# Will this change to a Trainium2 kernel pass its check?

The kernel runs 3 model parts in a row (pythia1b, helium, granmoe) on the 8 cores of one Trainium2 chip. It is written with Tile and Bass and kept as a source tree under src/, which a build step joins into one file. The check builds it, runs it in the instruction-level simulator with the race detector on, and compares the outputs with a reference. The source before the change passes.

## The change

~~~diff
--- a/src/common/rows.py
+++ b/src/common/rows.py
@@ -1,19 +1,21 @@
 from src.common import evacuate, transpose
 from src.common.names import P
 Q = 96
-def turn(k, s, own, rows, which, *marks):
+def turn(k, s, own, which, rows, out, *marks):
     nc, n = k.nc, len(which)
     bank = k.banks.next(s)
     pairs = [(bank.b[0:Q, P * (n * t + i):P * (n * t + i + 1)], own[j][:, Q * t:Q * (t + 1)]) for t in range(2) for i, j in enumerate(which)]
     done = transpose.into(k, bank, pairs, P, *marks)
-    out = rows[:, :, 0, P * which[0]:P * (which[-1] + 1)]
-    there = evacuate.copy(k, nc.vector, bank, done, out, bank.b[0:Q, 0:2 * P * n].rearrange("p (t f) -> p t f", t=2))
+    src = bank.b[0:Q, 0:2 * P * n].rearrange("p (t j f) -> p t j f" if len(out.shape) == 4 else "p (t f) -> p t f", t=2, f=out.shape[-1])
+    there = evacuate.copy(k, nc.vector, bank, done, out, src)
     s.frees(done, *(own[j] for j in which))
     s.frees(there, rows)
 def send(k, dst, src, cols=slice(0, 256)):
     k.x.send_home(dst[:, :, :, :], lambda r: [(dst[:, t, r, cols], src[:, t, 0, cols]) for t in range(2)])
+def send_tiles(k, rows):
+    k.x.send_home(rows[:], lambda r: [(rows[:, t, j, r], rows[:, t, j, 0]) for t in range(2) for j in range(2)])
 def store(k, engines, stores):
     for _ in k.x.at_home(*engines):
         for queue, rows, out in stores:
-            queue.dma_start(out=out.rearrange("(t p) n -> p t n", p=Q), in_=rows.rearrange("p t r f -> p t (r f)"))
+            queue.dma_start(out=out.rearrange("(t p) n -> p t n", p=Q), in_=rows)
 
--- a/src/helium/down.py
+++ b/src/helium/down.py
@@ -1,18 +1,19 @@
 from src.common import evacuate, matmul
-from src.common.names import P
+from src.common.names import ALU, P
+from src.common.order import wait
 from src.helium.config import FF, LAST, ROWS
 def tile(k, s, d):
     nc, p = k.nc, k.he
     bank = k.banks.next(s)
     pairs = [(p.w_down[f // 2][0:n, f % 2, d * P:(d + 1) * P], p.hid[f][0:n]) for f, n in enumerate(FF)]
-    done = matmul.group(k, bank, bank.f[:, 0:ROWS], pairs)
+    done = ready = matmul.group(k, bank, bank.f[:, 0:ROWS], pairs)
     if d < 8:
-        first = evacuate.copy(k, nc.scalar, bank, done, p.last[:, d, :], bank.f[:, LAST])
-        s.frees(first, p.last)
-        there = evacuate.copy(k, nc.vector, bank, first, p.part[:, d, :], bank.f[:, 0:ROWS])
-    else:
-        there = evacuate.copy(k, nc.scalar if d % 2 else nc.vector, bank, done, p.part[:, d, :], bank.f[:, 0:ROWS])
-    s.frees(there, p.part)
+        ready = evacuate.copy(k, nc.scalar, bank, done, p.last[:, d, :], bank.f[:, LAST])
+        s.frees(ready, p.last)
+    row, part = k.py.y[d % 2], p.part[d // 8]
+    wait(nc.vector, ready)
+    bank.free = k.dve.up(nc.vector.scalar_tensor_tensor(out=part[:, d % 8, :], in0=row[:, d // 2, :], scalar=0.125, in1=bank.f[:, 0:ROWS], op0=ALU.mult, op1=ALU.add))
+    s.frees(bank.free, part, row)
     return done
 def tiles(k, s, which):
     p = k.he
--- a/src/helium/fold.py
+++ b/src/helium/fold.py
@@ -1,13 +1,11 @@
 from src.common import evacuate, fold
 from src.helium.config import ROWS
-from src.pythia1b.config import LATE
 def tile(k, s, j):
     p = k.he
     bank = k.banks.next(s)
-    res = k.py.own[LATE][j]
-    done = fold.parts(k, bank, bank.f[:, 0:ROWS], [p.recv[:, r, j, :] for r in range(8)])
-    there = evacuate.add_tensor(k, bank, done, p.own[j][:], bank.f[:, 0:ROWS], res[:])
-    s.frees(done, p.recv)
-    s.frees(there, p.own[j], res)
+    done = fold.parts(k, bank, bank.f[:, 0:ROWS], [p.recv[j][:, r, :] for r in range(8)])
+    there = evacuate.copy(k, k.nc.vector, bank, done, p.own[j][:], bank.f[:, 0:ROWS])
+    s.frees(done, p.recv[j])
+    s.frees(there, p.own[j])
     return there
 
--- a/src/helium/plan.py
+++ b/src/helium/plan.py
@@ -15,10 +15,10 @@
         self.sums = a("small", 11008, "h_sums", [P, ROWS], BF, (8, 8))
         self.h = [a("part", 6144 + 3072 * j, f"h{j}", [P, 8, ROWS], BF, (8, 8)) for j in range(2)]
         self.hid = [a("hid", 384 * f, f"h_hid{f}", [P, ROWS], BF, (8, 9)) for f in range(len(FF))]
-        self.part = a("part", 6144, "h_part", [P, 16, ROWS], BF, (9, 10))
-        self.recv = a("late", 0, "h_recv", [P, 8, 2, ROWS], BF, (9, 11))
+        self.part = [a("part", 6144 + 3072 * j, f"h_part{j}", [P, 8, ROWS], BF, (9, 10)) for j in range(2)]
+        self.recv = [a("late", 3072 * j, f"h_recv{j}", [P, 8, ROWS], BF, (9, 11)) for j in range(2)]
         self.last = a("small", 11520, "last_part", [P, 8, 24], BF, (9, 10))
         self.last_recv = a("small", 0, "last_recv", [P, 8, 8, 24], BF, (0, 10))
         self.own = [a("small", 7680 + 384 * j, f"h_own{j}", [P, ROWS], BF, (10, 11)) for j in range(2)]
-        self.rows = a("mlp", 8192, "h_rows", [96, 2, 8, 256], BF, (10, 11))
+        self.rows = a("mlp", 8192, "h_rows", [96, 2, 2, 8, P], BF, (10, 11))
 
--- a/src/schedule.py
+++ b/src/schedule.py
@@ -16,10 +16,10 @@
     k = Kernel(tc, ins, outs)
     setup.place(k)
     k.py, k.he, k.gr = PythiaPlan(k), HeliumPlan(k), GranmoePlan(k)
-    targets = [*k.py.recv[LATE], *k.py.recv[EARLY], *k.py.y, k.he.last_recv, k.he.recv, k.gr.recv, k.he.rows, k.py.rows[EARLY]]
+    targets = [*k.py.recv[LATE], *k.py.recv[EARLY], *k.py.y, k.he.last_recv, *k.he.recv, k.gr.recv, k.he.rows, k.py.rows[EARLY]]
     with tc.manual_schedule():
         k.nc.gpsimd.memset(k.gr.recv[:], 0.0)
-        k.x = Exchange(k, [t[:] for t in targets] + [k.py.late_rows[:, :, :, :]], 16)
+        k.x = Exchange(k, [t[:] for t in targets] + [k.py.late_rows[:, :, :, :]], 17)
         first_rows(k)
         attention_and_late_rows(k)
         late_exchange(k)
@@ -80,7 +80,7 @@
         wait(k.nc.sync, k.mark["hid", EARLY, 6])
         k.stream.run(s, helium_load.gate_up(k, 1))
         up.tiles(k, s, EARLY, (7,))
-        rows.turn(k, s, p.own[LATE], p.rows[LATE], (0, 1))
+        rows.turn(k, s, p.own[LATE], (0, 1), p.rows[LATE], p.rows[LATE][:, :, 0])
     rows.send(k, p.late_rows, p.rows[LATE])
 def helium(k):
     with Section(k) as s:
@@ -105,39 +105,41 @@
         down.tiles(k, s, EARLY, EVEN[5:6])
         helium_down.tiles(k, s, range(8))
     k.x.send(k.he.last_recv[:], k.he.last[:], repeat="R p d t -> S p R d t")
+    k.x.scatter_parts(k.he.recv[0][:], k.he.part[0][:])
     with Section(k) as s:
         helium_down.tiles(k, s, range(8, 16))
         output.zeros(k, s)
-    k.x.send(k.he.recv[:], k.he.part[:], rearrange="R p (S a) t -> S p R a t")
+    k.x.scatter_parts(k.he.recv[1][:], k.he.part[1][:])
 def granmoe(k):
     p, he = k.py, k.he
     with Section(k) as s:
         down.tiles(k, s, EARLY, EVEN[6:])
     out = k.outs[0]
-    rows.store(k, [ENG.SP], [(k.nc.sync, p.rows[LATE][:], out[192:384, 0:256]), (k.nc.sync, p.late_rows[:, :, 1:8], out[192:384, 256:])])
+    rows.store(k, [ENG.SP], [(k.nc.sync, p.rows[LATE][:, :, 0], out[192:384, 0:256]),
+                            (k.nc.sync, p.late_rows[:, :, 1:8].rearrange("p t r f -> p t (r f)"), out[192:384, 256:])])
     with Section(k) as s:
         keys.pairs(k, s, range(12))
-        down.tiles(k, s, EARLY, ODD[:6])
+        down.tiles(k, s, EARLY, ODD[:5])
         folded = [helium_fold.tile(k, s, j) for j in range(2)]
-        wait(k.nc.gpsimd, folded[0])
+        wait(k.nc.gpsimd, folded[1])
         h, squared = granmoe_norm.rows(k, s)
-        down.tiles(k, s, EARLY, ODD[6:7])
+        down.tiles(k, s, EARLY, ODD[5:6])
         root = granmoe_norm.root(k, s, squared)
         there = granmoe_project.emit(k, s, h, root)
-        rows.turn(k, s, he.own, he.rows, (0, 1), *folded)
+        rows.turn(k, s, he.own, (0, 1), he.rows, he.rows[:, :, :, 0], *folded)
+        down.tiles(k, s, EARLY, ODD[6:7])
+    k.x.scatter_parts(p.recv[EARLY][0][:], p.part[EARLY][0][:])
+    rows.send_tiles(k, he.rows)
+    with Section(k) as s:
+        new, _ = granmoe_project.turn(k, s, there)
         down.tiles(k, s, EARLY, ODD[7:8])
-    k.x.scatter_parts(p.recv[EARLY][0][:], p.part[EARLY][0][:])
     k.x.scatter_parts(p.recv[EARLY][1][:], p.part[EARLY][1][:])
-    rows.send(k, he.rows, he.rows)
     with Section(k) as s:
-        new, marks = granmoe_project.turn(k, s, there)
-        warm.fill(k, s, 5)
-        wait(k.nc.tensor, *marks)
         there = granmoe_scores.emit(k, s)
         folded = fold.tile(k, s, EARLY, 0)
         warm.fill(k, s, 10)
         there = granmoe_mix.turn(k, s, there)
-        rows.turn(k, s, p.own[EARLY], p.rows[EARLY], (0,), folded)
+        rows.turn(k, s, p.own[EARLY], (0,), p.rows[EARLY], p.rows[EARLY][:, :, 0, 0:128], folded)
     rows.send(k, p.rows[EARLY], p.rows[EARLY], slice(0, 128))
     with Section(k) as s:
         there = granmoe_mix.values(k, s, there, new)
@@ -148,11 +150,12 @@
     p = k.py
     with Section(k) as s:
         folded = fold.tile(k, s, EARLY, 1)
-        rows.turn(k, s, p.own[EARLY], p.rows[EARLY], (1,), folded)
+        rows.turn(k, s, p.own[EARLY], (1,), p.rows[EARLY], p.rows[EARLY][:, :, 0, 128:256], folded)
     rows.send(k, p.rows[EARLY], p.rows[EARLY], slice(128, 256))
     with Section(k) as s:
         warm.fill(k, s, 16)
         output.finish(k, s)
     k.nc.scalar.dma_start(out=k.outs[2][:, :], in_=k.gr.rows[:])
-    rows.store(k, [ENG.SP], [(k.nc.sync, k.he.rows[:], k.outs[1][:, :]), (k.nc.sync, p.rows[EARLY][:], k.outs[0][0:192, :])])
+    rows.store(k, [ENG.SP], [(k.nc.sync, k.he.rows[:].rearrange("p t j r f -> p t (j r f)"), k.outs[1][:, :]),
+                            (k.nc.sync, p.rows[EARLY][:].rearrange("p t r f -> p t (r f)"), k.outs[0][0:192, :])])
 
~~~

## Review

The diff raises the Exchange count from 16 to 17 in src/schedule.py and reorders the sends around granmoe. What is the order of sections, sends and waits in lines 1 to 80 of that file before the change?

~~~text
$ cat -n src/schedule.py | sed -n '1,80p'
1	from src.common import rows, setup, warm
2	from src.common.exchange import Exchange
3	from src.common.kernel import Kernel
4	from src.common.names import ACT, ENG
5	from src.common.order import Section, wait
6	from src.granmoe import keys, load as granmoe_load, mix as granmoe_mix, norm as granmoe_norm, output, project as granmoe_project
7	from src.granmoe import rotation, scores as granmoe_scores
8	from src.granmoe.plan import Plan as GranmoePlan
9	from src.helium import down as helium_down, fold as helium_fold, gate, load as helium_load, norm as helium_norm
10	from src.helium.plan import Plan as HeliumPlan
11	from src.pythia1b import down, fold, load, mix, norm, project, scores, tables, up
12	from src.pythia1b.config import EARLY, LATE
13	from src.pythia1b.plan import Plan as PythiaPlan
14	EVEN, ODD = range(0, 16, 2), range(1, 16, 2)
15	def run(tc, ins, outs):
16	    k = Kernel(tc, ins, outs)
17	    setup.place(k)
18	    k.py, k.he, k.gr = PythiaPlan(k), HeliumPlan(k), GranmoePlan(k)
19	    targets = [*k.py.recv[LATE], *k.py.recv[EARLY], *k.py.y, k.he.last_recv, k.he.recv, k.gr.recv, k.he.rows, k.py.rows[EARLY]]
20	    with tc.manual_schedule():
21	        k.nc.gpsimd.memset(k.gr.recv[:], 0.0)
22	        k.x = Exchange(k, [t[:] for t in targets] + [k.py.late_rows[:, :, :, :]], 16)
23	        first_rows(k)
24	        attention_and_late_rows(k)
25	        late_exchange(k)
26	        helium(k)
27	        granmoe(k)
28	        ends(k)
29	        k.x.close()
30	    k.arena.close()
31	def first_rows(k):
32	    weights = load.weights(k)
33	    setup.early(k)
34	    with Section(k) as s:
35	        load.rows(k, s)
36	        k.nc.scalar.preload_act_table(ACT.Sqrt)
37	        k.stream.batch(s, k.small[0], k.vectors[0].loads(), k.nc.scalar)
38	        k.stream.batch(s, k.small[1], k.vectors[1].loads(), k.nc.sync)
39	        k.stream.run(s, weights[:8])
40	        k.stream.batch(s, k.small[5], load.angles(k) + granmoe_load.angles(k), k.nc.sync)
41	        k.stream.run(s, weights[8:])
42	        norm.emit(k, s)
43	    load.residual(k)
44	    project.emit(k)
45	    rotation.emit(k)
46	def attention_and_late_rows(k):
47	    p = k.py
48	    with Section(k) as s:
49	        k.stream.run(s, helium_load.gate_up(k, 0))
50	        scores.emit(k, s)
51	        up.tiles(k, s, LATE, (0, 1, 2))
52	        mix.turn(k, s, LATE)
53	        up.tiles(k, s, LATE, (3,))
54	        mix.values(k, s, LATE)
55	        up.tiles(k, s, LATE, (4,))
56	        mix.turn(k, s, EARLY)
57	        up.tiles(k, s, LATE, (5,))
58	        mix.values(k, s, EARLY)
59	        up.tiles(k, s, LATE, (6, 7))
60	        s.frees(k.mark["scores"], p.q, p.k)
61	    with Section(k) as s:
62	        tables.residual(k, s)
63	    for j, which in enumerate((EVEN, ODD)):
64	        with Section(k) as s:
65	            down.tiles(k, s, LATE, which)
66	        k.x.scatter_parts(p.recv[LATE][j][:], p.part[LATE][j][:])
67	def late_exchange(k):
68	    p = k.py
69	    with Section(k) as s:
70	        up.tiles(k, s, EARLY, (0,))
71	        wait(k.nc.vector, k.mark["hid", EARLY, 0])
72	        fold.tile_on_dve(k, s, LATE, 0)
73	        up.tiles(k, s, EARLY, (1, 2, 3, 4))
74	    k.x.gather_tiles(p.y[0][:], p.own[LATE][0][:])
75	    with Section(k) as s:
76	        fold.tile(k, s, LATE, 1)
77	    k.x.gather_tiles(p.y[1][:], p.own[LATE][1][:])
78	    with Section(k) as s:
79	        up.tiles(k, s, EARLY, (5, 6))
80	        wait(k.nc.sync, k.mark["hid", EARLY, 6])
~~~

Lines 1 to 80 of src/schedule.py showed the order up to late_exchange, with p.y filled by two gather_tiles sends at 74 and 77, but not granmoe. What stands in helium, granmoe and ends from line 80 on?

~~~text
$ cat -n src/schedule.py | sed -n '80,159p'
80	        wait(k.nc.sync, k.mark["hid", EARLY, 6])
81	        k.stream.run(s, helium_load.gate_up(k, 1))
82	        up.tiles(k, s, EARLY, (7,))
83	        rows.turn(k, s, p.own[LATE], p.rows[LATE], (0, 1))
84	    rows.send(k, p.late_rows, p.rows[LATE])
85	def helium(k):
86	    with Section(k) as s:
87	        k.nc.scalar.preload_act_table(ACT.Sqrt)
88	        gains = helium_norm.gains(k, s)
89	        down.tiles(k, s, EARLY, EVEN[:5], k.nc.scalar)
90	        total = helium_norm.squares(k, s)
91	        first = [gate.first_products(k, s, gains), *(gate.products(k, s, f) for f in (1, 2))]
92	        root = helium_norm.root(k, s, total)
93	        for f, made in enumerate(first):
94	            gate.finish(k, s, f, *made, root)
95	        gate.tiles(k, s, (3,), root)
96	    with Section(k) as s:
97	        gate.tiles(k, s, (4, 5, 6), root)
98	        keys.pad(k, s)
99	        k.stream.run(s, helium_load.down(k))
100	        k.stream.run(s, granmoe_load.output(k))
101	        k.stream.run(s, granmoe_load.cache(k, "k"))
102	        k.stream.run(s, granmoe_load.projections(k))
103	        k.stream.run(s, granmoe_load.cache(k, "v"))
104	    with Section(k) as s:
105	        down.tiles(k, s, EARLY, EVEN[5:6])
106	        helium_down.tiles(k, s, range(8))
107	    k.x.send(k.he.last_recv[:], k.he.last[:], repeat="R p d t -> S p R d t")
108	    with Section(k) as s:
109	        helium_down.tiles(k, s, range(8, 16))
110	        output.zeros(k, s)
111	    k.x.send(k.he.recv[:], k.he.part[:], rearrange="R p (S a) t -> S p R a t")
112	def granmoe(k):
113	    p, he = k.py, k.he
114	    with Section(k) as s:
115	        down.tiles(k, s, EARLY, EVEN[6:])
116	    out = k.outs[0]
117	    rows.store(k, [ENG.SP], [(k.nc.sync, p.rows[LATE][:], out[192:384, 0:256]), (k.nc.sync, p.late_rows[:, :, 1:8], out[192:384, 256:])])
118	    with Section(k) as s:
119	        keys.pairs(k, s, range(12))
120	        down.tiles(k, s, EARLY, ODD[:6])
121	        folded = [helium_fold.tile(k, s, j) for j in range(2)]
122	        wait(k.nc.gpsimd, folded[0])
123	        h, squared = granmoe_norm.rows(k, s)
124	        down.tiles(k, s, EARLY, ODD[6:7])
125	        root = granmoe_norm.root(k, s, squared)
126	        there = granmoe_project.emit(k, s, h, root)
127	        rows.turn(k, s, he.own, he.rows, (0, 1), *folded)
128	        down.tiles(k, s, EARLY, ODD[7:8])
129	    k.x.scatter_parts(p.recv[EARLY][0][:], p.part[EARLY][0][:])
130	    k.x.scatter_parts(p.recv[EARLY][1][:], p.part[EARLY][1][:])
131	    rows.send(k, he.rows, he.rows)
132	    with Section(k) as s:
133	        new, marks = granmoe_project.turn(k, s, there)
134	        warm.fill(k, s, 5)
135	        wait(k.nc.tensor, *marks)
136	        there = granmoe_scores.emit(k, s)
137	        folded = fold.tile(k, s, EARLY, 0)
138	        warm.fill(k, s, 10)
139	        there = granmoe_mix.turn(k, s, there)
140	        rows.turn(k, s, p.own[EARLY], p.rows[EARLY], (0,), folded)
141	    rows.send(k, p.rows[EARLY], p.rows[EARLY], slice(0, 128))
142	    with Section(k) as s:
143	        there = granmoe_mix.values(k, s, there, new)
144	        warm.fill(k, s, 5)
145	        output.project(k, s, there)
146	    output.send(k)
147	def ends(k):
148	    p = k.py
149	    with Section(k) as s:
150	        folded = fold.tile(k, s, EARLY, 1)
151	        rows.turn(k, s, p.own[EARLY], p.rows[EARLY], (1,), folded)
152	    rows.send(k, p.rows[EARLY], p.rows[EARLY], slice(128, 256))
153	    with Section(k) as s:
154	        warm.fill(k, s, 16)
155	        output.finish(k, s)
156	    k.nc.scalar.dma_start(out=k.outs[2][:, :], in_=k.gr.rows[:])
157	    rows.store(k, [ENG.SP], [(k.nc.sync, k.he.rows[:], k.outs[1][:, :]), (k.nc.sync, p.rows[EARLY][:], k.outs[0][0:192, :])])
~~~

Lines 1 to 80 of src/schedule.py named Exchange from src/common/exchange.py with a count of 16 that the diff raises to 17. How does Exchange number, order and wait for its sends, and what do scatter_parts and send_home expect?

~~~text
$ cat -n src/common/exchange.py | sed -n '1,70p'
1	from concourse.replica_groups import get_cc_xor_peer_info
2	from src.common.names import CORES, ENG
3	ALL = [list(range(CORES))]
4	ARMS = 128
5	class Exchange:
6	    def __init__(self, k, targets, slots):
7	        self.k = k
8	        self.guard = k.tc.collective(replica_groups=ALL, shared_outs=targets, sems=slots)
9	        self.cc = self.guard.__enter__()
10	        self.slot = 0
11	    def close(self):
12	        self.guard.__exit__(None, None, None)
13	    def send(self, dst, src, **pattern):
14	        sem = self.cc.sems[self.slot]
15	        self.slot += 1
16	        inc = self.cc.remote_dma_broadcast_einops(dst, src, remote_sem=sem, **pattern)
17	        self.cc.wait_inc(sem, inc, acquire=[dst])
18	    def scatter_parts(self, dst, src):
19	        self.send(dst, src, rearrange="R p S t -> S p R t")
20	    def gather_tiles(self, dst, src):
21	        self.send(dst, src, repeat="R p t -> S p R t")
22	    def send_home(self, whole, pairs):
23	        sem = self.cc.sems[self.slot]
24	        self.slot += 1
25	        for arm in self.k.tc.SwitchCoreId([ENG.Pool], n=ARMS):
26	            rank = arm.logical % CORES
27	            if rank:
28	                peer = get_cc_xor_peer_info(arm.logical, rank)
29	                for dst, src in pairs(rank):
30	                    self.cc.remote_dma(dst, src, remote_sem=sem, pid=peer.peer_pid, routing_id=peer.peer_routing_id, dma_engine_mask=peer.peer_dma_mask)
31	            else:
32	                masks = (get_cc_xor_peer_info(arm.logical + r, r).peer_dma_mask for r in range(1, CORES))
33	                self.cc.wait_inc(sem, len(pairs(1)) * sum(mask.bit_count() for mask in masks), acquire=[whole])
34	    def at_home(self, *engines):
35	        for arm in self.k.tc.SwitchCoreId(engines, n=ARMS):
36	            if arm.logical % CORES == 0:
37	                yield
~~~

Exchange takes one semaphore per send and calls wait_inc at line 17 or 33 with acquire on the target; the granmoe hunk shows marks waited at 135 of src/schedule.py, which the diff drops. The diff reads k.py.y in helium down. Where is y placed, and until which step?

~~~text
$ cat -n src/pythia1b/plan.py | sed -n '1,60p'
1	from src.common.names import BF, F32, P
2	from src.pythia1b.config import FF_TILES, HALF, K, Q, ROWS
3	class Plan:
4	    def __init__(self, k):
5	        a = k.arena.place
6	        self.w_k = a("early", 0, "w_k", [P, K, 256], BF, (0, 2))
7	        self.w_q = a("early", 8192, "w_q", [P, K, 256], BF, (0, 2))
8	        self.w_v = a("early", 16384, "w_v", [P, K, 256], BF, (0, 2))
9	        self.x = [a("early", 24576 + 4096 * i, f"x{i}", [P, 2048], BF, (0, 1)) for i in range(3)]
10	        self.xt = a("early", 36864, "xt", [P, K, ROWS], BF, (1, 2))
11	        self.ha = a("early", 49152, "ha", [P, K, ROWS], BF, (1, 2))
12	        self.hm = a("hm", 0, "hm", [P, K, ROWS], BF, (1, 6))
13	        self.w_o = a("mlp", 0, "w_o", [P, 2, 2048], BF, (0, 10))
14	        self.w_up = [a("mlp", 8192 * (1 + i), f"w_up{i}", [P, 4, 1024], BF, (0, 6)) for i in range(4)]
15	        self.w_down = [a("mlp", 8192 * (5 + i), f"w_down{i}", [P, 2, 2048], BF, (0, 10)) for i in range(4)]
16	        self.stats = a("att", 5376, "stats", [P, 3, 4, 6], F32, (1, 1))
17	        self.mv = a("att", 5664, "mv", [P, 3, 5], F32, (1, 1))
18	        self.soft = a("const", 1536, "soft", [Q, 4, 4], F32, (3, 4))
19	        self.bias = a("const", 1600, "bias_od", [P, 2], F32, (0, 11))
20	        self.xc = a("att", 2304, "xc", [P, 3, 256], BF, (1, 6))
21	        self.angles = [a("att", 1536 + 384 * i, f"angles{i}", [P, 3, 64], BF, (0, 1)) for i in range(2)]
22	        self.xct = a("att", 0, "xct", [P, 2, ROWS], BF, (0, 11))
23	        self.cos = a("att", 3840, "cos", [64, ROWS], BF, (0, 2))
24	        self.sin = a("att", 4608, "sin", [64, ROWS], BF, (0, 2))
25	        self.k = a("att", 5376, "k", [P, 2, ROWS], BF, (2, 4))
26	        self.q = a("att", 6912, "q", [P, 2, ROWS], BF, (2, 4))
27	        self.v = a("att", 8448, "v", [P, 3, 256], BF, (2, 4))
28	        self.turn = a("att", 9984, "turn", [64, 2, ROWS], F32, (2, 2))
29	        self.p = [a("att", 9984 + 768 * i, f"p{i}", [Q, ROWS], BF, (3, 4)) for i in range(4)]
30	        self.pt = [a("att", 3840, "pt_early", [P, 2, HALF], BF, (4, 4)), a("att", 13056, "pt_late", [P, 3, HALF], BF, (4, 4))]
31	        self.mix = [a("att", 1536, "mix_early", [P, 2, HALF], BF, (4, 10)), a("att", 4608, "mix_late", [P, 2, HALF], BF, (4, 5))]
32	        self.hid = [[a("hid", 3072 * (1 - h) + 384 * f, f"hid{h}{f}", [P, HALF], BF, (4, 5) if h else (6, 10)) for f in range(FF_TILES)] for h in range(2)]
33	        self.part = [[a("part", 3072 * j, f"part{h}{j}", [P, 8, HALF], BF, (5, 6) if h else (7, 11)) for j in range(2)] for h in range(2)]
34	        self.recv = [None, [a("late", 3072 * j, f"recv1{j}", [P, 8, HALF], BF, (0, 6)) for j in range(2)]]
35	        self.recv[0] = [a(*at, f"recv0{j}", [P, 8, HALF], BF, life) for j, (at, life) in enumerate(((("att", 2304), (7, 11)), (("mlp", 24576), (10, 11))))]
36	        self.y = [a("late", 6144 + 3072 * j, f"y{j}", [P, 8, HALF], BF, (0, 10)) for j in range(2)]
37	        self.own = [[a("small", 6144 + 768 * (1 - h) + 384 * j, f"own{h}{j}", [P, HALF], BF, (5, 11)) for j in range(2)] for h in range(2)]
38	        self.acc = a("small", 9472, "acc", [P, HALF], F32, (6, 6))
39	        self.rows = [a("mlp", 16384, "rows0", [Q, 2, 8, 256], BF, (10, 11)), a("small", 8448, "rows1", [Q, 2, 1, 256], BF, (6, 11))]
40	        self.late_rows = k.nc.dram_tensor("late_rows", [Q, 2, 8, 256], BF)
~~~

Lines 132 to 136 of src/schedule.py showed granmoe_project.turn returning new and marks, with nc.tensor waiting on the marks before granmoe_scores.emit. Which writes do the marks stand for, and does turn order the matmul reads by any other way?

~~~text
$ cat -n src/granmoe/project.py | sed -n '1,60p'
1	from src.common import matmul
2	from src.common.names import ALU
3	from src.common.order import wait
4	from src.granmoe.config import K, ROWS
5	def emit(k, s, h, root):
6	    nc, p = k.nc, k.gr
7	    bank = k.banks.next(s)
8	    for i, w in enumerate((p.w_q, p.w_kv)):
9	        done = matmul.group(k, bank, bank.f[:, ROWS * i:ROWS * (i + 1)], [(w[:, c, :], p.h[:, c, :]) for c in range(K)], h)
10	    wait(nc.vector, done, root)
11	    factors = p.root[:].unsqueeze(1).to_broadcast([128, 2, ROWS])
12	    bank.free = k.dve.up(nc.vector.tensor_tensor(out=p.qkv[:], in0=bank.f[:, 0:2 * ROWS].rearrange("p (i b) -> p i b", i=2), in1=factors, op=ALU.mult))
13	    s.frees(done, p.h, p.w_q, p.w_kv)
14	    s.frees(bank.free, p.root, p.qkv)
15	    return bank.free
16	def turn(k, s, there):
17	    nc, p = k.nc, k.gr
18	    bank = k.banks.next(s)
19	    wait(nc.tensor, bank.free, there)
20	    for g in range(2):
21	        nc.tensor.matmul(bank.f[:, ROWS * g:ROWS * (g + 1)], lhsT=p.rot[:, g, :], rhs=p.qkv[:, 0, :], start=True, stop=True)
22	    done = k.pe.up(nc.tensor.matmul(bank.f[:, 2 * ROWS:3 * ROWS], lhsT=p.rot[0:64, 2, :], rhs=p.qkv[0:64, 1, :], start=True, stop=True))
23	    vbank = k.banks.next(s)
24	    wait(nc.tensor, vbank.free)
25	    vdone = k.pe.up(nc.tensor.transpose(vbank.b[0:ROWS, 0:64], p.qkv[64:128, 1, :], k.use(k.ident)[64:128, 64:128]))
26	    wait(nc.scalar, vdone)
27	    vbank.free = k.act.up(nc.scalar.copy(out=p.vn[:], in_=vbank.b[0:ROWS, 0:64]))
28	    wait(nc.sync, vbank.free)
29	    new = k.stream.load(s, p.v[2], p.v[2][64:65, :, :], p.vn[:])
30	    copies = ((nc.vector, nc.vector.tensor_copy, k.dve), (nc.scalar, nc.scalar.copy, k.act))
31	    marks = []
32	    for d, (engine, copy, count) in enumerate(copies):
33	        r = slice(64 * d, 64 * d + 64)
34	        wait(engine, done, k.mark["qb0"])
35	        src = bank.f[r, 0:2 * ROWS].rearrange("p (g b d) -> p b g d", g=2, d=2)[:, :, :, d]
36	        count.up(copy(out=p.qb[r].rearrange("p (b c) -> p b c", c=52)[:, :, 2 * d:2 * d + 2], in_=src))
37	        src = bank.f[r, 2 * ROWS:3 * ROWS].rearrange("p (b d) -> p b d", d=2)[:, :, d]
38	        marks.append(count.up(copy(out=p.kt[r, :, 320], in_=src)))
39	        s.frees(marks[-1], p.qb, p.kt)
40	    bank.free = marks[1]
41	    s.frees(done, p.rot, p.qkv)
42	    s.frees(vdone, p.qkv)
43	    s.frees(vbank.free, p.vn)
44	    s.frees(new, p.vn)
45	    return new, marks
~~~

Names in the diff, py.y and gr.recv and he.part with their frees, have to be found at each use. Which lines of src use y or marks, and where do the plans place tiles in late, part, small and mlp?

~~~text
$ grep -rnE '\.y\b|a\("(late|part|small|mlp)"|\.marks?\b' src
src/schedule.py:19:    targets = [*k.py.recv[LATE], *k.py.recv[EARLY], *k.py.y, k.he.last_recv, k.he.recv, k.gr.recv, k.he.rows, k.py.rows[EARLY]]
src/schedule.py:60:        s.frees(k.mark["scores"], p.q, p.k)
src/schedule.py:71:        wait(k.nc.vector, k.mark["hid", EARLY, 0])
src/schedule.py:74:    k.x.gather_tiles(p.y[0][:], p.own[LATE][0][:])
src/schedule.py:77:    k.x.gather_tiles(p.y[1][:], p.own[LATE][1][:])
src/schedule.py:80:        wait(k.nc.sync, k.mark["hid", EARLY, 6])
src/common/kernel.py:15:        self.mark = {}
src/pythia1b/down.py:13:    k.mark["down"] = there
src/pythia1b/mix.py:12:    done = transpose.into(k, bank, pairs, Q, k.mark["p", 2 * half], k.mark["p", 2 * half + 1])
src/pythia1b/mix.py:21:    k.mark["pt", half] = there
src/pythia1b/mix.py:27:        done = matmul.group(k, bank, bank.f[:, 0:HALF], pairs, k.mark["pt", half])
src/pythia1b/mix.py:29:    k.mark["mix", half] = there
src/pythia1b/norm.py:6:    wait(k.nc.vector, k.mark["x", i])
src/pythia1b/norm.py:7:    k.mark["stats"] = k.dve.up(k.nc.vector.bn_stats(out=k.py.stats[:, i, c, :], in_=k.py.x[i][:, 512 * c:512 * c + 512]))
src/pythia1b/norm.py:10:    m = k.dve.up(nc.vector.bn_aggr(out=p.mv[:, i, 0:2], in_=p.stats[:, i]), after=k.mark["stats"])
src/pythia1b/plan.py:13:        self.w_o = a("mlp", 0, "w_o", [P, 2, 2048], BF, (0, 10))
src/pythia1b/plan.py:14:        self.w_up = [a("mlp", 8192 * (1 + i), f"w_up{i}", [P, 4, 1024], BF, (0, 6)) for i in range(4)]
src/pythia1b/plan.py:15:        self.w_down = [a("mlp", 8192 * (5 + i), f"w_down{i}", [P, 2, 2048], BF, (0, 10)) for i in range(4)]
src/pythia1b/plan.py:33:        self.part = [[a("part", 3072 * j, f"part{h}{j}", [P, 8, HALF], BF, (5, 6) if h else (7, 11)) for j in range(2)] for h in range(2)]
src/pythia1b/plan.py:34:        self.recv = [None, [a("late", 3072 * j, f"recv1{j}", [P, 8, HALF], BF, (0, 6)) for j in range(2)]]
src/pythia1b/plan.py:36:        self.y = [a("late", 6144 + 3072 * j, f"y{j}", [P, 8, HALF], BF, (0, 10)) for j in range(2)]
src/pythia1b/plan.py:37:        self.own = [[a("small", 6144 + 768 * (1 - h) + 384 * j, f"own{h}{j}", [P, HALF], BF, (5, 11)) for j in range(2)] for h in range(2)]
src/pythia1b/plan.py:38:        self.acc = a("small", 9472, "acc", [P, HALF], F32, (6, 6))
src/pythia1b/plan.py:39:        self.rows = [a("mlp", 16384, "rows0", [Q, 2, 8, 256], BF, (10, 11)), a("small", 8448, "rows1", [Q, 2, 1, 256], BF, (6, 11))]
src/pythia1b/up.py:12:    k.mark["hid", half, f] = bank.free
src/pythia1b/scores.py:22:        k.mark["p", i], k.mark["scores"] = there, done
src/pythia1b/load.py:7:        k.mark["x", i] = k.stream.batch(s, k.small[2 + i], [(p.x[i], p.x[i][:], x[i * P:(i + 1) * P, :])], k.nc.scalar)
src/pythia1b/rotary.py:9:    wait(nc.vector, there, k.mark.get("turned"))
src/pythia1b/rotary.py:13:    k.mark["turned"] = k.dve.up(nc.vector.tensor_tensor(out=t[0:TURNED, 0, :], in0=p.turn[:, 0, :], in1=p.turn[:, 1, :], op=ALU.add), after=bank.free)
src/pythia1b/rotary.py:14:    return k.mark["turned"]
src/granmoe/mix.py:25:    wait(nc.vector, done, k.mark["mix0"])
src/granmoe/norm.py:15:        inst = nc.tensor.matmul(out.rearrange("p (r j t) -> p r j t", r=4, j=2)[:, :, j, :], lhsT=k.ident[:], rhs=k.py.y[j][:, 0:4, LAST], start=False, stop=j == 1, skip_group_check=True)
src/granmoe/norm.py:23:    s.frees(done, he.last_recv, *k.py.y)
src/granmoe/output.py:7:    k.mark["qb0"] = k.dve.up(nc.vector.memset(p.qb[:], 0.0))
src/granmoe/output.py:8:    k.mark["mix0"] = k.dve.up(nc.vector.memset(p.mix[:], 0.0))
src/granmoe/output.py:9:    s.frees(k.mark["qb0"], p.qb)
src/granmoe/output.py:10:    s.frees(k.mark["mix0"], p.mix)
src/granmoe/project.py:34:        wait(engine, done, k.mark["qb0"])
src/granmoe/plan.py:12:        self.w_o = a("mlp", 36864, "g_w_o", [P, 2, 1024], BF, (8, 10))
src/granmoe/plan.py:29:        self.recv = a("small", 3072, "g_recv", [P, 8, 192], BF, (0, 11))
(57 lines in all)
~~~

The new helium down calls wait and k.dve.up, and Section.frees keeps the ordering between readers and later writers. How do wait, Section and the semaphore counters in src/common/order.py work?

~~~text
$ cat -n src/common/order.py | sed -n '1,70p'
1	class Count:
2	    def __init__(self, tc, name):
3	        self.name, self.sem = name, tc.alloc_semaphore(name)
4	        self.n = 0
5	        self.entry = 0
6	        self.seen = {}
7	    def up(self, inst, after=None, by=1):
8	        if after is not None and after[1] > after[0].entry:
9	            inst.wait_op(after[0].sem, after[1] - after[0].entry, "sem-ge")
10	        inst.then_inc(self.sem, by)
11	        self.n += by
12	        return self, self.n
13	def wait(engine, *marks):
14	    for mark in marks:
15	        if mark is None:
16	            continue
17	        count, value = mark
18	        if value > count.entry and value > count.seen.get(engine, 0):
19	            engine.wait_ge(count.sem, value - count.entry)
20	            count.seen[engine] = value
21	class Section:
22	    def __init__(self, k):
23	        self.k, self.done, self.last, self.constants = k, {}, {}, {}
24	    def __enter__(self):
25	        for count in self.k.counts:
26	            count.entry = count.n
27	            count.seen = {}
28	        self.guard = self.k.tc.tile_critical(done=self.done)
29	        self.guard.__enter__()
30	        self.banks = {}
31	        self.k.section = self
32	        return self
33	    def frees(self, mark, *tensors):
34	        count, value = mark
35	        assert value > count.entry, "a mark from before this section"
36	        for t in tensors:
37	            before = self.last.get((t.name, count.name))
38	            self.last[t.name, count.name] = (count, max(value, before[1] if before else 0), t)
39	    def __exit__(self, *exc):
40	        if exc[0] is None:
41	            for bank in self.banks.values():
42	                if bank.free is not None and bank.free[1] > bank.free[0].entry:
43	                    self.frees(bank.free, bank.tensor)
44	            for count, value, t in self.last.values():
45	                self.done.setdefault((count.sem, value - count.entry), []).append(t[:])
46	            for count in self.k.counts:
47	                if count.n > count.entry:
48	                    self.done.setdefault((count.sem, count.n - count.entry), [])
49	            if self.done:
50	                self.done[next(iter(self.done))].extend(t[:] for t in self.constants.values())
51	            self.k.section = None
52	        return self.guard.__exit__(*exc)
~~~

The plan puts y in late 6144 to 12287 until 10; project.py line 40 frees its bank with the scalar mark while lines 34 to 38 also read it on vector; Section.frees covers qb and kt with both. What does granmoe norm do on gpsimd after the moved wait, and which tiles does it overwrite or read?

~~~text
$ cat -n src/granmoe/norm.py | sed -n '1,60p'
1	from src.common import rms, setup
2	from src.common.names import ACT, ALU
3	from src.common.order import wait
4	from src.granmoe.config import EPS, K, ROWS
5	from src.helium.config import LAST
6	def rows(k, s):
7	    nc, p, he = k.nc, k.gr, k.he
8	    nc.scalar.preload_act_table(ACT.Sqrt)
9	    bank = k.banks.next(s)
10	    wait(nc.tensor, bank.free)
11	    out = bank.f[:, 0:K * ROWS]
12	    for r in range(8):
13	        nc.tensor.matmul(out, lhsT=k.use(k.ident)[:], rhs=he.last_recv[:, r, :, :], start=r == 0, stop=False, skip_group_check=True)
14	    for j in range(2):
15	        inst = nc.tensor.matmul(out.rearrange("p (r j t) -> p r j t", r=4, j=2)[:, :, j, :], lhsT=k.ident[:], rhs=k.py.y[j][:, 0:4, LAST], start=False, stop=j == 1, skip_group_check=True)
16	    done = k.pe.up(inst)
17	    wait(nc.vector, done)
18	    bank.free = there = k.dve.up(nc.vector.tensor_copy(out=p.y1[:], in_=out))
19	    wait(nc.scalar, there)
20	    squared = k.act.up(nc.scalar.activation(out=p.sq[:], in_=p.y1[:], func=ACT.Square))
21	    gain = setup.columns(k, "granmoe_g_a", K).unsqueeze(2).to_broadcast([128, K, ROWS])
22	    h = k.dve.up(nc.vector.tensor_tensor(out=p.h[:], in0=p.y1[:], in1=gain, op=ALU.mult), after=there)
23	    s.frees(done, he.last_recv, *k.py.y)
24	    s.frees(h, p.y1, p.h)
25	    s.frees(squared, p.y1)
26	    return h, squared
27	def root(k, s, squared):
28	    p = k.gr
29	    bank = k.banks.next(s)
30	    summed = rms.add_squares(k, bank.f[:, 0:ROWS], [p.sq[:, c, :] for c in range(K)], True, True, bank.free, squared)
31	    there = rms.inverse_root(k, bank, summed, bank.f[:, 0:ROWS], p.root[:], 128 * K, setup.eps_column(k, EPS), ACT.Exp)
32	    s.frees(summed, p.sq)
33	    s.frees(there, p.root)
34	    return there
~~~

The list of placements was cut at 40 of 57 lines, so the neighbours of recv, part, rows and recv0 in late, part, mlp and small are not complete. Which tiles does the granmoe plan put there, at which offsets and lives?

~~~text
$ grep -rnE 'a\("|for .* in range|arena|\* ?1024|place\(' src/granmoe/plan.py
5:        a = k.arena.place
6:        self.w_q = a("tail", 0, "g_w_q", [P, K, P], BF, (0, 10))
7:        self.w_kv = a("tail", 2048, "g_w_kv", [P, K, P], BF, (0, 10))
8:        self.rot = a("tail", 4096, "g_rot", [P, 3, P], BF, (0, 10))
9:        self.sel = a("hid", 0, "g_sel", [P, 2, P], BF, (0, 2))
10:        self.swp = a("hid", 512, "g_swp", [P, 2, P], BF, (0, 2))
11:        self.angles = a("hid", 1024, "g_angles", [P, 2, 32], BF, (0, 2))
12:        self.w_o = a("mlp", 36864, "g_w_o", [P, 2, 1024], BF, (8, 10))
13:        self.keys = [a("hm", 3072 * j, f"g_keys{j}", [P, 24, 64], BF, (8, 9)) for j in range(3)]
14:        self.v = [a("att", 5376 + 3072 * j, f"g_v{j}", [P, 24, 64], BF, (5, 10)) for j in range(3)]
15:        self.kt = a("early", 0, "g_kt", [P, PAIRS, KEYS], BF, (9, 10))
16:        self.y1 = a("early", 14336, "g_y1", [P, K, ROWS], BF, (10, 11))
17:        self.sq = a("early", 14720, "g_sq", [P, K, ROWS], BF, (10, 10))
18:        self.h = a("early", 15104, "g_h", [P, K, ROWS], BF, (10, 10))
19:        self.root = a("early", 15488, "g_root", [P, ROWS], F32, (10, 10))
20:        self.qkv = a("early", 15584, "g_qkv", [P, 2, ROWS], BF, (10, 10))
21:        self.qb = a("early", 15680, "g_qb", [P, PAIRS * 52], BF, (10, 10))
22:        self.vn = a("early", 16928, "g_vn", [ROWS, 64], BF, (10, 10))
23:        self.p = a("early", 17056, "g_p", [48, KEYS], BF, (10, 10))
24:        self.pt = a("early", 17728, "g_pt", [P, 3, 48], BF, (10, 10))
25:        self.mix = a("early", 18016, "g_mix", [P, 2, ROWS], BF, (10, 10))
26:        self.y2 = a("early", 18112, "g_y2", [P, K, ROWS], BF, (11, 11))
27:        self.rows = a("early", 18496, "g_rows", [ROWS, 1024], BF, (11, 11))
28:        self.soft = a("early", 20544, "g_soft", [48, 4], F32, (10, 10))
29:        self.recv = a("small", 3072, "g_recv", [P, 8, 192], BF, (0, 11))
~~~

Helium's plan is changed by the diff and was shown only in part by it; its weights in mlp lie where he.rows and recv0[1] go. Which bytes and lives do the helium tiles have in late, mlp, att and hid?

~~~text
$ cat -n src/helium/plan.py | sed -n '1,30p'
1	from src.common.names import BF, F32, P
2	from src.helium.config import FF, K, PARTS, ROWS
3	class Plan:
4	    def __init__(self, k):
5	        a = k.arena.place
6	        self.w_gate = [a("early", at, f"w_gate{i}", [P, K, PARTS[i][1]], BF, (3, 8)) for i, at in enumerate((0, 32768))]
7	        self.w_up = [a("early", at, f"h_w_up{i}", [P, K, PARTS[i][1]], BF, (3, 8)) for i, at in enumerate((16384, 44544))]
8	        self.w_down = [a("mlp", 8192 * (1 + i), f"h_w_down{i}", [P, 2, 2048], BF, (8, 9)) for i in range(3)]
9	        self.w_down.append(a("mlp", 32768, "h_w_down3", [P, 1, 2048], BF, (8, 9)))
10	        self.g = [a("early", 56320 + 768 * i, f"g{i}", [P, ROWS], F32, (8, 8)) for i in range(2)]
11	        self.u = [a("early", 57856 + 768 * i, f"u{i}", [P, ROWS], F32, (8, 8)) for i in range(2)]
12	        self.root = a("early", 59392, "root", [P, ROWS], F32, (8, 8))
13	        self.sq = [a("hm", 9216 + 1536 * i, f"sq{i}", [P, 4, ROWS], BF, (8, 8)) for i in range(2)]
14	        self.acc = a("small", 9472, "h_acc", [P, 2, ROWS], F32, (8, 8))
15	        self.sums = a("small", 11008, "h_sums", [P, ROWS], BF, (8, 8))
16	        self.h = [a("part", 6144 + 3072 * j, f"h{j}", [P, 8, ROWS], BF, (8, 8)) for j in range(2)]
17	        self.hid = [a("hid", 384 * f, f"h_hid{f}", [P, ROWS], BF, (8, 9)) for f in range(len(FF))]
18	        self.part = a("part", 6144, "h_part", [P, 16, ROWS], BF, (9, 10))
19	        self.recv = a("late", 0, "h_recv", [P, 8, 2, ROWS], BF, (9, 11))
20	        self.last = a("small", 11520, "last_part", [P, 8, 24], BF, (9, 10))
21	        self.last_recv = a("small", 0, "last_recv", [P, 8, 8, 24], BF, (0, 10))
22	        self.own = [a("small", 7680 + 384 * j, f"h_own{j}", [P, ROWS], BF, (10, 11)) for j in range(2)]
23	        self.rows = a("mlp", 8192, "h_rows", [96, 2, 8, 256], BF, (10, 11))
~~~

Norm has no gpsimd instruction, so the wait on folded holds the Pool queue ahead of the scatters; helium's w_down[2] lies at mlp 24576 until step 9, where recv0[1] goes from step 10. What do the docs say of tile_critical, its done marks at the next section, and of collective semaphores and wait_inc?

~~~text
$ grep -rnE 'tile_critical|done=|wait_inc|sems=|sems\b.*(max|limit|at most|16)' docs
(library or docs, not printed)
~~~

Exchange.slot takes one semaphore for each send, and 17 are asked for, while the printed schedule also has output.send, whose sends were not seen; PSUM bank reuse is open too. How many sends does src make, how many banks are in the ring, and which lines read or free qb and kt?

~~~text
$ grep -rnE '\.x\.|rows\.send|output\.send|send_home|class Banks|def next|range\(8\)\]|p\.qb|p\.kt|scalar_tensor_tensor|prod\(' src
src/schedule.py:29:        k.x.close()
src/schedule.py:66:        k.x.scatter_parts(p.recv[LATE][j][:], p.part[LATE][j][:])
src/schedule.py:74:    k.x.gather_tiles(p.y[0][:], p.own[LATE][0][:])
src/schedule.py:77:    k.x.gather_tiles(p.y[1][:], p.own[LATE][1][:])
src/schedule.py:84:    rows.send(k, p.late_rows, p.rows[LATE])
src/schedule.py:107:    k.x.send(k.he.last_recv[:], k.he.last[:], repeat="R p d t -> S p R d t")
src/schedule.py:111:    k.x.send(k.he.recv[:], k.he.part[:], rearrange="R p (S a) t -> S p R a t")
src/schedule.py:129:    k.x.scatter_parts(p.recv[EARLY][0][:], p.part[EARLY][0][:])
src/schedule.py:130:    k.x.scatter_parts(p.recv[EARLY][1][:], p.part[EARLY][1][:])
src/schedule.py:131:    rows.send(k, he.rows, he.rows)
src/schedule.py:141:    rows.send(k, p.rows[EARLY], p.rows[EARLY], slice(0, 128))
src/schedule.py:146:    output.send(k)
src/schedule.py:152:    rows.send(k, p.rows[EARLY], p.rows[EARLY], slice(128, 256))
src/common/evacuate.py:23:        inst = nc.vector.scalar_tensor_tensor(out=out, in0=in_, scalar=column, in1=other, op0=ALU.add, op1=ALU.add)
src/common/banks.py:8:class Banks:
src/common/banks.py:10:        self.ring = [Bank(nc, i) for i in range(8)]
src/common/banks.py:12:    def next(self, section):
src/common/rows.py:14:    k.x.send_home(dst[:, :, :, :], lambda r: [(dst[:, t, r, cols], src[:, t, 0, cols]) for t in range(2)])
src/common/rows.py:16:    for _ in k.x.at_home(*engines):
src/common/exchange.py:22:    def send_home(self, whole, pairs):
src/pythia1b/norm.py:19:    return k.dve.up(nc.vector.scalar_tensor_tensor(out=p.mv[:, i, 4:5], in0=p.mv[:, i, 0:1], scalar=-1.0, in1=p.mv[:, i, 3:4], op0=ALU.mult, op1=ALU.mult), after=m)
src/pythia1b/norm.py:28:    pairs = [(bank.b[:, c * P:(c + 1) * P], p.x[i][:, first(c):first(c) + 509:4]) for c in range(8)]
src/pythia1b/fold.py:7:    done = fold.parts_on_dve(k, s, p.acc, [recv[:, r, :] for r in range(8)])
src/pythia1b/fold.py:8:    there = k.dve.up(nc.vector.scalar_tensor_tensor(out=out[:], in0=p.acc[:], scalar=p.bias[:, j:j + 1], in1=p.xct[:, j, columns(half)], op0=ALU.add, op1=ALU.add))
src/pythia1b/fold.py:15:    done = fold.parts(k, bank, bank.f[:, 0:HALF], [recv[:, r, :] for r in range(8)])
src/granmoe/output.py:7:    k.mark["qb0"] = k.dve.up(nc.vector.memset(p.qb[:], 0.0))
src/granmoe/output.py:9:    s.frees(k.mark["qb0"], p.qb)
src/granmoe/output.py:21:    k.x.send_home(recv[:], lambda r: [(recv[:, r], recv[:, 0])])
src/granmoe/output.py:25:    done = fold.parts(k, bank, bank.f[:, 0:K * ROWS], [p.recv[:, r, :] for r in range(8)])
src/granmoe/output.py:28:    bank.free = there = k.dve.up(nc.vector.scalar_tensor_tensor(out=p.y2[:], in0=summed, scalar=RESIDUAL, in1=p.y1[:], op0=ALU.mult, op1=ALU.add))
src/granmoe/project.py:36:        count.up(copy(out=p.qb[r].rearrange("p (b c) -> p b c", c=52)[:, :, 2 * d:2 * d + 2], in_=src))
src/granmoe/project.py:38:        marks.append(count.up(copy(out=p.kt[r, :, 320], in_=src)))
src/granmoe/project.py:39:        s.frees(marks[-1], p.qb, p.kt)
src/granmoe/scores.py:7:    done = matmul.group(k, bank, out, [(p.qb[:, 48 * i:48 * i + 48], p.kt[:, i, :]) for i in range(PAIRS)], *marks)
src/granmoe/scores.py:9:    s.frees(done, p.qb, p.kt)
src/granmoe/keys.py:13:    there = evacuate.copy(k, nc.scalar if i % 2 else nc.vector, bank, done, p.kt[:, i, 0:320], bank.f[:, 0:320])
src/granmoe/keys.py:15:    s.frees(there, p.kt)
src/helium/gate.py:4:ORDER = [2 * r + j for j in range(2) for r in range(8)]
src/helium/fold.py:8:    done = fold.parts(k, bank, bank.f[:, 0:ROWS], [p.recv[:, r, j, :] for r in range(8)])
~~~

The docs hits were not printed. The src grep showed 13 sends before the change, 14 after, below 17 slots; eight PSUM banks in a ring; and scores reading qb and kt, which project.py frees with both marks. Does the changed kernel pass the check?

## Verdict

1. The change adds y/8 to each helium part, splits part and recv in two, reorders rows and sends, and drops the wait on marks.
2. Values: schedule.py:74 and 77 gather y, and gate.py:4 orders tiles as 2r+j, so y[d % 2][:, d // 2] is tile d. Eight parts restore y. Tile 8j+r lands in rows[:, :, j, r], which the store flattens in that order. The columns LAST are still copied without y, and norm.py:15 still adds it.
3. Memory: part and recv keep their bytes (6144 + 3072j, 3072j). y (late 6144 on, to step 10) meets no placement that was read. recv[0] lands on recv1[0] only after y arrived, thus after each peer's fold.
4. recv0[1] at mlp 24576 lies on h_w_down[2], he.rows on h_w_down[0]. Before, Pool waited for folded[0] over one recv; now for folded[1], later on the same vector count and covering both halves.
5. Marks: project.py:39 frees qb and kt with vector and scalar counts. scores.py:7 reads both in a later section, which likely waits at entry by order.py:44-48. project.py:40 frees the bank with the scalar mark alone; the qb wait orders the vector read.
6. Slots: 14 sends, 17 semaphores. send_home counts len(pairs), now four.
7. Weightiest risk: step 5. The full text on done= and the limit on semaphores were not read and stay open, as does bf16 rounding; all likely hold.

Forecast: passes.

## The check

~~~text
tile_stack_pythia1b_helium_granmoe.py: 49 modules, 1377 lines
Relative error of output 0 in the simulator: 4.121e-03
Relative error of output 1 in the simulator: 4.930e-03
Relative error of output 2 in the simulator: 4.998e-03
1 passed
~~~

## What the pass rests on

The check passed with all three outputs near 0.5 percent error or below, but the dropped wait on marks was closed only by likely reasoning. In docs/trainium-docs/programming-models/02-tile.md, lines 118 to 165 on critical sections: which engines wait at entry, and for which tiles and keys of done=?

~~~text
$ cat -n docs/trainium-docs/programming-models/02-tile.md | sed -n '116,166p'
(library or docs, not printed)
~~~

The question of qb and kt across sections depends on what else makes the tensor engine wait for vector. Which engine evacuates a tile of ODD in pythia1b down, and which marks does it free?

~~~text
$ cat -n src/pythia1b/down.py | sed -n '1,30p'
1	from src.common import evacuate, matmul
2	from src.common.names import P
3	from src.pythia1b.config import FF_TILES, HALF, HEAD_TILES
4	def tile(k, s, half, d, engine):
5	    nc, p = k.nc, k.py
6	    bank = k.banks.next(s)
7	    cols = slice(d * P, (d + 1) * P)
8	    pairs = [(p.w_o[:, m, cols], p.mix[half][:, m, :]) for m in range(HEAD_TILES)]
9	    pairs += [(p.w_down[f // 2][:, f % 2, cols], p.hid[half][f][:]) for f in range(FF_TILES)]
10	    done = matmul.group(k, bank, bank.f[:, 0:HALF], pairs)
11	    there = evacuate.copy(k, engine or (nc.scalar if d // 2 % 2 else nc.vector), bank, done, p.part[half][d % 2][:, d // 2, :], bank.f[:, 0:HALF])
12	    s.frees(there, p.part[half][d % 2])
13	    k.mark["down"] = there
14	    return done
15	def tiles(k, s, half, which, engine=None):
16	    p = k.py
17	    for d in which:
18	        done = tile(k, s, half, d, engine)
19	    s.frees(done, p.w_o, *p.w_down, p.mix[half], *p.hid[half])
~~~

The grep showed scores.py lines 7 and 9 with matmul.group over qb and kt and a name marks. What does scores.emit wait for on the tensor engine before those matmuls?

~~~text
$ cat -n src/granmoe/scores.py | sed -n '1,30p'
1	from src.common import matmul, softmax
2	from src.granmoe.config import KEYS, PAIRS
3	def emit(k, s, *marks):
4	    p = k.gr
5	    bank = k.banks.next(s)
6	    out = bank.f[0:48, 0:KEYS]
7	    done = matmul.group(k, bank, out, [(p.qb[:, 48 * i:48 * i + 48], p.kt[:, i, :]) for i in range(PAIRS)], *marks)
8	    there = softmax.rows(k, bank, done, out, p.p[:], p.soft)
9	    s.frees(done, p.qb, p.kt)
10	    s.frees(there, p.p, p.soft)
11	    return there
~~~

The docs lines answer the entry question for sections with done=: later code that depends on what a body did with a listed tile is held until that tile's listed values are reached. Line 11 of pythia1b/down.py puts tile 15 on scalar, and schedule.py passes no marks to scores.emit. Does the read of qb and kt race once line 39 of project.py lists only the scalar mark?

Line 39 of src/granmoe/project.py lists qb and kt under both the vector and the scalar count. Since the change dropped the wait on marks, these listed values are what makes the scores matmuls in the later section wait for the two halves of the copies. Freed by the scalar mark alone, the tiles count as finished when scalar is done; the vector copies into partitions 0 to 63 then have no order before the tensor engine's read, and tile 15 of down is evacuated on scalar.

~~~diff
--- a/src/granmoe/project.py
+++ b/src/granmoe/project.py
@@ -36,7 +36,8 @@
         count.up(copy(out=p.qb[r].rearrange("p (b c) -> p b c", c=52)[:, :, 2 * d:2 * d + 2], in_=src))
         src = bank.f[r, 2 * ROWS:3 * ROWS].rearrange("p (b d) -> p b d", d=2)[:, :, d]
         marks.append(count.up(copy(out=p.kt[r, :, 320], in_=src)))
-        s.frees(marks[-1], p.qb, p.kt)
+        if d:
+            s.frees(marks[-1], p.qb, p.kt)
     bank.free = marks[1]
     s.frees(done, p.rot, p.qkv)
     s.frees(vdone, p.qkv)
~~~

The build likely succeeds, and the race detector likely reports a RaceCondition between the vector copy into g_qb or g_kt and the tensor engine's scores matmul that reads it.

~~~text
tile_stack_pythia1b_helium_granmoe.py: 49 modules, 1378 lines
E   concourse.bass_interp.WorkerRaceCondition: Worker process crashed during simulation: 2 (exit code 1), 3 (exit code 1), 4 (exit code 1), 5 (exit code 1), 6 (exit code 1), 7 (exit code 1), 8 (exit code 1)
E   Worker 2 raised bass_rust.RaceCondition: Single-core race (core 1)
E   READ(timed_kernel/g_kt_224) without proper synchronization with prior op WRITE(timed_kernel/g_kt_224) which is DVE instruction #196, but this READ is only synchronized with DVE instructions through #192.
E   Prior Instruction I-3237 : DVE TensorCopy wait:S[act]>=79 out=[dt.bfloat16@timed_kernel/g_kt_224_set+320:[[3852, 64], [321, 12]]] in=[dt.float32@bank6_set+48:[[512, 64], [2, 12]]]  update:S[dve]++1 layer=timed_kernel
E   Current Instruction I-3264 :  PE Matmult wait:S[act]>=87 out=[dt.float32@bank1_set:[[512, 48], [1, 321]]] in=[dt.bfloat16@timed_kernel/g_kt_224_set:[[3852, 128], [1, 321]], dt.bfloat16@timed_kernel/g_qb_230_set:[[624, 128], [1, 48]]] start_tensor_calc=True stop_tensor_calc=False tile_size=(128, 64) tile_position=(0, 0)  layer=timed_kernel
E   Prior WRITE AP: PhysicalAccessPattern(ap=[[3852, 64], [321, 12]], offset=320, dtype=dt.bfloat16, dynamic_ap_info=None, memref='timed_kernel/g_kt_224', memsetref='timed_kernel/g_kt_224_set', shape_register=None, bass_ap=None)
E   Current READ AP: PhysicalAccessPattern(ap=[[3852, 128], [1, 321]], offset=0, dtype=dt.bfloat16, dynamic_ap_info=None, memref='timed_kernel/g_kt_224', memsetref='timed_kernel/g_kt_224_set', shape_register=None, bass_ap=None)
E   Shadow view of prior WRITE:1482
E   Shadow view of current READ:1483
E   Prior Instruction Traceback:
E     File "test_sim_stack_pythia1b_helium_granmoe.py", line 1161, in test_tile_stack_pythia1b_helium_granmoe
E       _rtest()
E     File "test_sim_stack_pythia1b_helium_granmoe.py", line 867, in test_tile_stack_pythia1b_helium_granmoe
E       _ret = tile_stack_pythia1b_helium_granmoe_kernel(tc, ins, outs)
E     File "src/main.py:15, in tile_stack_pythia1b_helium_granmoe_kernel
E       schedule__run(tc, ins, outs)
E     File "src/schedule.py:27, in schedule__run
E       schedule__granmoe(k)
E     File "src/schedule.py:134, in schedule__granmoe
E       new, _ = granmoe_project__turn(k, s, there)
E     File "src/granmoe/project.py:38, in granmoe_project__turn
E       marks.append(count.up(copy(out=p.kt[r, :, 320], in_=src)))
E   Current Instruction Traceback:
E     File "test_sim_stack_pythia1b_helium_granmoe.py", line 1161, in test_tile_stack_pythia1b_helium_granmoe
E       _rtest()
E     File "test_sim_stack_pythia1b_helium_granmoe.py", line 867, in test_tile_stack_pythia1b_helium_granmoe
E       _ret = tile_stack_pythia1b_helium_granmoe_kernel(tc, ins, outs)
E     File "src/main.py:15, in tile_stack_pythia1b_helium_granmoe_kernel
E       schedule__run(tc, ins, outs)
E     File "src/schedule.py:27, in schedule__run
E       schedule__granmoe(k)
E     File "src/schedule.py:138, in schedule__granmoe
E       there = granmoe_scores__emit(k, s)
E     File "src/granmoe/scores.py:7, in granmoe_scores__emit
E       done = common_matmul__group(k, bank, out, [(p.qb[:, 48 * i:48 * i + 48], p.kt[:, i, :]) for i in range(granmoe_config__PAIRS)], *marks)
E     File "src/common/matmul.py:7, in common_matmul__group
E       inst = nc.tensor.matmul(out, lhsT=left, rhs=right, start=i == 0, stop=i == last)
E   caused by RuntimeError: in instruction I-3264: OpDebugInfo(OpDebugInfoData { op_name: None, tensorizer_id: None, filename: Some("tile_stack_pythia1b_helium_granmoe.py"), lineno: Some(615), bass_funcname: Some("common_matmul__group"), kernel_name: Some("test_tile_stack_pythia1b_helium_granmoe:timed_kernel"), 
E   (The other workers' errors are in this exception's `raised`, and on stderr.)
1 failed
~~~

## Why

The change drops the tensor engine's wait on marks and puts granmoe_scores.emit in a later section than granmoe_project.turn. Line 39 of src/granmoe/project.py still frees qb and kt under both the vector and the scalar count, and Section hands these values to done=. With the vector value no longer listed for these tiles, the reported scores matmul carried a wait on act alone, and worker 2 raised a RaceCondition: its read of g_kt lacked synchronization with the DVE copy of line 38. That run does not isolate qb, the gpsimd wait on folded[1], the memory placements or the 17 semaphores. The scores matmuls held with the wait on marks in one section (source before) or both counts freed for kt across sections (the change), and failed with the scalar count alone freed across sections.

Read before the verdict: src/schedule.py:1-80, src/schedule.py:80-159, src/common/exchange.py:1-70, src/pythia1b/plan.py:1-60, src/granmoe/project.py:1-60, src/common/order.py:1-70, src/granmoe/norm.py:1-60, src/helium/plan.py:1-30.
